# Will this change to a Trainium2 kernel pass its check?

The kernel runs 3 model parts in a row (beit, dsv2, gptneo) on the 8 cores of one Trainium2 chip. It is written with Tile and Bass and kept as a source tree under src/, which a build step joins into one file. The check builds it, runs it in the instruction-level simulator with the race detector on, and compares the outputs with a reference. The source before the change passes.

## The change

~~~diff
--- a/src/beit/mlp.py
+++ b/src/beit/mlp.py
@@ -1,22 +1,27 @@
 from concourse import mybir
+from src.beit.config import TILES
 from src.common.consts import first_column
 from src.common.order import NUMBER
 from src.common.sems import RING
 ACT = mybir.ActivationFunctionType
 UP, DOWN = (1, 2, 4, 5), (0, 3, 6, 7)
 def landing(t):
-    return t.hall0, t.hall1
+    return t.hall0, t.hall1, t.hall2, t.hall3
 def up(nc, arena, c, t, s):
     b = first_column("beit_b_up")
     load = NUMBER["beit.wup"]
     nc.tensor.wait_ge(s.ring[load % RING], 16 * (load // RING + 1))
-    for k in range(4):
-        for m in range(4):
-            mm = nc.tensor.matmul(arena.bank(UP[m]), t.wup[:, k, m * 128:(m + 1) * 128], t.hall0[:, :, k, :], start=k == 0, stop=False)
-    mm.then_inc(s.pe, 1)
+    *first, last = zip(TILES, landing(t))
+    for p, (tiles, hall) in enumerate(first):
+        for i, k in enumerate(tiles):
+            for m in range(4):
+                mm = nc.tensor.matmul(arena.bank(UP[m]), t.wup[:, k, m * 128:(m + 1) * 128], hall[:, :, i, :], start=p == i == 0, stop=False)
+        if p == 0:
+            mm.then_inc(s.pe, 1)
+    tiles, hall = last
     for m in range(4):
-        for k in range(4, 8):
-            mm = nc.tensor.matmul(arena.bank(UP[m]), t.wup[:, k, m * 128:(m + 1) * 128], t.hall1[:, :, k - 4, :], start=False, stop=k == 7)
+        for i, k in enumerate(tiles):
+            mm = nc.tensor.matmul(arena.bank(UP[m]), t.wup[:, k, m * 128:(m + 1) * 128], hall[:, :, i, :], start=False, stop=i == 1)
         mm.then_inc(s.pe, 1)
         nc.scalar.wait_ge(s.pe, m + 2)
         nc.scalar.activation(t.hid[:, m, :], arena.bank(UP[m]), ACT.Gelu_apprx_tanh, bias=c.cols_a[:, b + m:b + m + 1],
--- a/src/beit/out_proj.py
+++ b/src/beit/out_proj.py
@@ -67,9 +67,8 @@
     nc.tensor.wait_ge(s.dve, dve + 3)
     for p in range(2):
         turn(nc, arena.bank16((7, 3)[p]), (t.hn[:, k * 128:(k + 1) * 128] for k in (2 * p, 2 * p + 1)), c.eye).then_inc(s.pe, 1)
-    for p in range(4):
+    for p, hs in enumerate((t.hs0, t.hs1, t.hs2, t.hs3)):
         tp, on_dve = arena.bank16((7, 3)[p % 2]), p % 2
-        hs = (t.hs0, t.hs1)[p // 2][:, 2 * on_dve:2 * on_dve + 2, :]
         (nc.scalar, nc.vector)[on_dve].wait_ge(s.pe, pe + 2 + on_dve)
         for i, j in enumerate(TILES[p]):
             n, k = j // 4, j % 4
--- a/src/beit/plan.py
+++ b/src/beit/plan.py
@@ -21,11 +21,15 @@
     "beit.lsa": ("up", 1024, [128, 512], BF16),
     "beit.bor": ("up", 2048, [1, 1024], BF16),
     "beit.lsr": ("up", 4096, [1, 1024], BF16),
-    "beit.hs0": ("act", 8192, [128, 4, 64], BF16),
-    "beit.hs1": ("act", 8704, [128, 4, 64], BF16),
+    "beit.hs0": ("act", 8192, [128, 2, 64], BF16),
+    "beit.hs1": ("act", 8448, [128, 2, 64], BF16),
+    "beit.hs2": ("act", 8704, [128, 2, 64], BF16),
+    "beit.hs3": ("act", 8960, [128, 2, 64], BF16),
     "beit.x1bT": ("act", 9216, [128, 8, 64], F32),
-    "beit.hall0": ("up", 10240, [128, 8, 4, 64], BF16),
-    "beit.hall1": ("up", 14336, [128, 8, 4, 64], BF16),
+    "beit.hall0": ("up", 10240, [128, 8, 2, 64], BF16),
+    "beit.hall1": ("up", 12288, [128, 8, 2, 64], BF16),
+    "beit.hall2": ("up", 14336, [128, 8, 2, 64], BF16),
+    "beit.hall3": ("up", 16384, [128, 8, 2, 64], BF16),
     "beit.yall0": ("up", 18432, [128, 8, 2, 64], BF16),
     "beit.yall1": ("up", 20480, [128, 8, 2, 64], BF16),
     "beit.yall2": ("up", 22528, [128, 8, 2, 64], BF16),
--- a/src/beit/stages.py
+++ b/src/beit/stages.py
@@ -60,11 +60,10 @@
 def feed_forward(k):
     nc, tc, arena, c, s, t = k.nc, k.tc, k.arena, k.c, k.s, k.b
     land = [t.mixr, *mlp.landing(t), t.yall0, t.yall1, t.yall2, t.yall3, *dsv2.landing(k), k.d.rall, k.d.wkv]
-    with tc.collective(replica_groups=EVERY, shared_outs=[x[:] for x in land], sems=13) as cc:
+    with tc.collective(replica_groups=EVERY, shared_outs=[x[:] for x in land], sems=15) as cc:
         scatter(cc, 0, t.mixr[:], t.mixT[:], "R p (S c) -> S p R c")
         own_rows(k)
         vectors(k)
-        dsv2.rank(k)
         dsv2.fold_query(k)
         done = {}
         with tc.tile_critical(name="beit_out", done=done):
@@ -74,15 +73,16 @@
             at = out_proj.project(nc, arena, c, t, s)
             warm(nc, arena, c, 6, 12)
             at = out_proj.norm(nc, arena, c, t, s, at)
-            done.update({mark: [x[:]] for back, x in ((1, t.hs0), (0, t.hs1)) for mark in ((s.act, at[1] - back), (s.dve, at[2] - back))})
+            done.update({(s.act, at[1] - 1): [t.hs0[:]], (s.dve, at[2] - 1): [t.hs1[:]], (s.act, at[1]): [t.hs2[:]], (s.dve, at[2]): [t.hs3[:]]})
             at = out_proj.turn_residual(nc, arena, c, t, s, at)
             settle(done, s, at, [t.mixr, t.wo, t.lsa, t.bor, t.x1, t.stats, t.aggr, t.small, t.hn, t.x1bT, t.bls, c.eye, c.eye32, c.halves, c.ones,
                                  c.cols_a, c.eps6, *[arena.banks[i] for i in (0, 2, 3, 4, 5, 6, 7)]])
-        for p, (dst, src) in enumerate(zip(mlp.landing(t), (t.hs0, t.hs1))):
-            gather(cc, 1 + p, flat(dst), src[:].rearrange("p k c -> p (k c)"), hold=p == 1)
+        for p, (dst, src) in enumerate(zip(mlp.landing(t), (t.hs0, t.hs1, t.hs2, t.hs3))):
+            gather(cc, (1, 2, 13, 14)[p], flat(dst), src[:].rearrange("p k c -> p (k c)"), hold=p == 3)
         dsv2.tables(k)
         dsv2.fold_own(k)
         gather(cc, 12, k.d.wkv[:], k.d.wkvs[:])
+        dsv2.rank(k)
         done = {}
         with tc.tile_critical(name="beit_mlp", done=done):
             nc.scalar.preload_act_table_set("gelu_apprx_tanh_and_others")
--- a/src/dsv2/routing.py
+++ b/src/dsv2/routing.py
@@ -5,34 +5,32 @@
 LEAST = 32
 def constants(nc, t):
     nc.gpsimd.iota(t.lane[:], [[0, 1]], base=1, channel_multiplier=1, allow_small_or_imprecise_dtypes=True)
-def rank(nc, arena, c, t, s):
-    gates = arena.bank(1, 384)
+def gates(nc, arena, c, t, s):
     landed(nc.tensor, s, "dsv2.grow")
-    nc.tensor.matmul(gates, c.ones[0:1, :], t.grow[:], start=True, stop=True).then_inc(s.pe, 1)
+    nc.tensor.matmul(arena.bank(1, 384), c.ones[0:1, :], t.grow[:], start=True, stop=True).then_inc(s.pe, 1)
     nc.vector.wait_ge(s.pe, 1)
-    nc.vector.tensor_scalar(t.some[:], gates, 0.0, None, ALU.not_equal).then_inc(s.dve, 1)
-    nc.vector.tensor_copy(t.gates[:], gates).then_inc(s.dve, 1)
+    nc.vector.tensor_copy(t.gates[:], arena.bank(1, 384)).then_inc(s.dve, 1)
+def rank(nc, t, s):
+    nc.vector.tensor_scalar(t.some[:], t.gates[:], 0.0, None, ALU.not_equal).then_inc(s.dve, 1)
     nc.vector.wait_ge(s.dve, 1)
     for a in range(3):
         tile = t.some[:, a * 128:a * 128 + 128]
         nc.vector.tensor_tensor_scan(t.rank[:, a * 128:a * 128 + 128], tile, tile, 0.0, ALU.add, ALU.max).then_inc(s.dve, 1)
-    nc.vector.wait_ge(s.dve, 5)
+    nc.vector.wait_ge(s.dve, 4)
     nc.vector.tensor_reduce(t.most[:], t.rank[:, 127:384:128], mybir.AxisListType.X, ALU.max).then_inc(s.dve, 1)
     nc.vector.scalar_tensor_tensor(t.st[:], t.rank[:], t.lane[:], t.some[:], ALU.is_equal, ALU.mult).then_inc(s.dve, 1)
-    nc.vector.wait_ge(s.dve, 6)
+    nc.vector.wait_ge(s.dve, 5)
     nc.vector.tensor_scalar(t.count[:], t.most[:], float(LEAST), None, ALU.max).then_inc(s.dve, 1)
-    return 1, 0, 8, 0
-def columns(nc, t, s):
+    return 0, 0, 7, 0
+def columns(nc, arena, c, t, s):
+    tp = arena.bank16(1)
+    turn(nc, tp, (t.st[:, a * 128:a * 128 + 128] for a in range(3)), c.eye).then_inc(s.pe, 1)
+    nc.vector.wait_ge(s.pe, 1)
+    nc.vector.tensor_copy(t.sel[:].rearrange("p a n -> p (a n)"), tp[:, 0:384]).then_inc(s.dve, 1)
+    nc.tensor.wait_ge(s.dve, 1)
     n = nc.tensor.value_load(t.count[0:1, 0:1], min_val=LEAST, max_val=128)
     one, three = nc.tensor.shape_register(0), nc.tensor.shape_register(1)
     nc.tensor.move_shape([one, three], [[(1, n)], [(1, n), (128, 3)]])
     nc.tensor.nop().then_inc(s.pe, 1)
-    return one, three
-def select(nc, arena, c, t, s, at):
-    pe, act, dve, pool = at
-    tp = arena.bank16(1)
-    turn(nc, tp, (t.st[:, a * 128:a * 128 + 128] for a in range(3)), c.eye).then_inc(s.pe, 1)
-    nc.vector.wait_ge(s.pe, pe + 1)
-    nc.vector.tensor_copy(t.sel[:].rearrange("p a n -> p (a n)"), tp[:, 0:384]).then_inc(s.dve, 1)
-    return pe + 1, act, dve + 1, pool
+    return (2, 0, 1, 0), (one, three)
 
--- a/src/dsv2/start.py
+++ b/src/dsv2/start.py
@@ -19,19 +19,19 @@
 def rank(k):
     s, t, done = k.s, k.d, {}
     with k.tc.tile_critical(name="dsv2_rank", done=done):
-        at = routing.rank(k.nc, k.arena, k.c, t, s)
-        settle(done, s, at, [t.grow, t.some, t.rank, t.most, t.count, t.lane, t.gates, t.st, k.c.ones, k.arena.banks[1]])
+        at = routing.rank(k.nc, t, s)
+        settle(done, s, at, [t.some, t.rank, t.most, t.count, t.lane, t.gates, t.st])
 def columns(k):
-    s, done = k.s, {}
+    s, t, done = k.s, k.d, {}
     with k.tc.tile_critical(name="dsv2_columns", done=done):
-        k.slots = routing.columns(k.nc, k.d, s)
-        done[(s.pe, 1)] = [k.d.count[:]]
+        at, k.slots = routing.columns(k.nc, k.arena, k.c, t, s)
+        settle(done, s, at, [t.count, t.st, t.sel, k.c.eye, k.arena.banks[1]])
 def tables(k):
     s, t, done = k.s, k.d, {}
     with k.tc.tile_critical(name="dsv2_tables", done=done):
+        routing.gates(k.nc, k.arena, k.c, t, s)
         at = weights.tables(k.nc, k.arena, k.c, t, s, config.SCALE, k.on_dve)
-        at = routing.select(k.nc, k.arena, k.c, t, s, at)
-        settle(done, s, at, [t.cs, t.cst, t.kcs, t.tab, t.town, t.qtab, t.st, t.sel, k.c.eye, k.c.ones, *[k.arena.banks[i] for i in (1, 6, 7)]])
+        settle(done, s, at, [t.cs, t.cst, t.kcs, t.tab, t.town, t.qtab, t.grow, t.gates, k.c.eye, k.c.ones, *[k.arena.banks[i] for i in (1, 6, 7)]])
 def landing(k):
     return k.d.hT0, k.d.hT1, k.d.hT2, k.d.hT3
 
--- a/src/dsv2/weights.py
+++ b/src/dsv2/weights.py
@@ -48,18 +48,18 @@
     nc.vector.tensor_copy(t.cs[:, :, 96:128], sin)
     nc.vector.tensor_scalar(t.cs[:, :, 64:96], sin, -1.0, None, ALU.mult).then_inc(s.dve, 1)
     out = arena.bank16(7)
-    nc.tensor.wait_ge(s.dve, 1)
+    nc.tensor.wait_ge(s.dve, 2)
     turn(nc, out, (t.cs[:, i, :] for i in range(3)), c.eye).then_inc(s.pe, 1)
     warm(nc, arena, c, 6, 8)
-    nc.vector.wait_ge(s.pe, 1)
+    nc.vector.wait_ge(s.pe, 2)
     nc.vector.tensor_copy(t.tab[:].rearrange("c (p i) -> c i p", i=3), out[:, 0:384].rearrange("c (i p) -> c i p", i=3)).then_inc(s.dve, 1)
-    nc.vector.wait_ge(s.dve, 2)
+    nc.vector.wait_ge(s.dve, 3)
     nc.vector.tensor_copy(t.town[:], t.tab[:, bass.ds((pid * 64 + 256) % 384, 64)]).then_inc(s.dve, 1)
-    nc.tensor.wait_ge(s.dve, 3)
+    nc.tensor.wait_ge(s.dve, 4)
     own = arena.bank16(7)[0:64, 384:512]
     nc.tensor.transpose(own, t.town[:], c.eye[:]).then_inc(s.pe, 1)
     nc.vector.tensor_scalar(t.qtab[:], t.tab[:], scale, None, ALU.mult)
-    nc.vector.wait_ge(s.pe, 2)
+    nc.vector.wait_ge(s.pe, 3)
     nc.vector.tensor_copy(t.kcs[:], own).then_inc(s.dve, 1)
-    return 2, 0, 4, 0
+    return 3, 0, 5, 0
 
~~~

## Review

The first question is which files and lines of src/ name the routing, rank, columns, tables, slots and gates pieces that the change moves.

~~~text
$ grep -rnE 'dsv2\.(rank|columns|tables|fold|landing)|k\.slots|start\.|routing\.|\.gates|\.grow|t\.some|t\.sel\b|d\.sel\b|t\.st\b|d\.st\b' src
src/common/order.py:3:    "beit.wo", "beit.bor", "beit.lsr", "dsv2.cos", "dsv2.sin", "dsv2.grow", "dsv2.lift", "dsv2.wqr", "dsv2.wg0",
src/beit/stages.py:28:    routing.constants(nc, d)
src/beit/stages.py:33:        done.update({(s.dve, 2): [t.sel[:], c.eye[:]], (s.dve, 4): [d.mine[:]]})
src/beit/stages.py:45:        done.update({(s.pe, 1): [t.sel[:], t.x[:], k.arena.banks[5][:]], (s.pool, 1): []})
src/beit/stages.py:62:    land = [t.mixr, *mlp.landing(t), t.yall0, t.yall1, t.yall2, t.yall3, *dsv2.landing(k), k.d.rall, k.d.wkv]
src/beit/stages.py:67:        dsv2.rank(k)
src/beit/stages.py:68:        dsv2.fold_query(k)
src/beit/stages.py:83:        dsv2.tables(k)
src/beit/stages.py:84:        dsv2.fold_own(k)
src/beit/stages.py:101:        for p, (dst, src) in enumerate(zip(dsv2.landing(k), finish.parts(t))):
src/beit/stages.py:116:    arena, t, s, done, pieces = k.arena, k.b, k.s, {}, dsv2.landing(k)
src/beit/plan.py:49:    "beit.sel": ("act", 7168, [128, 4, 64], BF16),
src/beit/out_proj.py:17:    nc.vector.memset(t.sel[:], 0.0).then_inc(s.dve, 1)
src/beit/out_proj.py:19:    nc.vector.tensor_copy(t.sel[:, bass.ds(pid // 2, 1), :], c.eye[:, bass.ds(pid % 2 * 64, 64)].unsqueeze(1)).then_inc(s.dve, 1)
src/beit/out_proj.py:22:        mm = accumulate(nc, arena.banks[5][64 * n:64 * n + 64, :], ((t.sel[:, i, :], t.x[:, i, n * 512:(n + 1) * 512]) for i in range(4)))
src/dsv2/stages.py:80:        of_products = hidden.Experts(nc, arena, c, t, s, h, k.slots).run(k.tile.fill)
src/dsv2/stages.py:82:        settle(done, s, h.last(), [*hidden.landed(t), t.xr, t.xs, t.ssall, t.rstc, t.gates, t.st, t.sel, t.sils, t.hids, t.sil, t.hs, t.hT, t.hid, t.hid6,
src/dsv2/experts.py:80:                                  t.sel[:, a, :].shape_from_register(self.one), start=True, stop=True)
src/dsv2/experts.py:124:            mm = nc.tensor.matmul(out[0:n, a * 128:a * 128 + 128], t.hT[:, i % 2, a, 0:n], t.st[:, a * 128:a * 128 + 128], start=True, stop=True)
src/dsv2/experts.py:127:        self.mark("dve", nc.vector.tensor_tensor(t.hid[0:n, j, :], out[0:n, :], t.gates[0:n, :], ALU.mult), "hid", j)
src/dsv2/routing.py:10:    landed(nc.tensor, s, "dsv2.grow")
src/dsv2/routing.py:11:    nc.tensor.matmul(gates, c.ones[0:1, :], t.grow[:], start=True, stop=True).then_inc(s.pe, 1)
src/dsv2/routing.py:13:    nc.vector.tensor_scalar(t.some[:], gates, 0.0, None, ALU.not_equal).then_inc(s.dve, 1)
src/dsv2/routing.py:14:    nc.vector.tensor_copy(t.gates[:], gates).then_inc(s.dve, 1)
src/dsv2/routing.py:17:        tile = t.some[:, a * 128:a * 128 + 128]
src/dsv2/routing.py:21:    nc.vector.scalar_tensor_tensor(t.st[:], t.rank[:], t.lane[:], t.some[:], ALU.is_equal, ALU.mult).then_inc(s.dve, 1)
src/dsv2/routing.py:34:    turn(nc, tp, (t.st[:, a * 128:a * 128 + 128] for a in range(3)), c.eye).then_inc(s.pe, 1)
src/dsv2/routing.py:36:    nc.vector.tensor_copy(t.sel[:].rearrange("p a n -> p (a n)"), tp[:, 0:384]).then_inc(s.dve, 1)
src/dsv2/start.py:22:        at = routing.rank(k.nc, k.arena, k.c, t, s)
src/dsv2/start.py:23:        settle(done, s, at, [t.grow, t.some, t.rank, t.most, t.count, t.lane, t.gates, t.st, k.c.ones, k.arena.banks[1]])
src/dsv2/start.py:27:        k.slots = routing.columns(k.nc, k.d, s)
src/dsv2/start.py:33:        at = routing.select(k.nc, k.arena, k.c, t, s, at)
src/dsv2/start.py:34:        settle(done, s, at, [t.cs, t.cst, t.kcs, t.tab, t.town, t.qtab, t.st, t.sel, k.c.eye, k.c.ones, *[k.arena.banks[i] for i in (1, 6, 7)]])
src/dsv2/plan.py:23:    "dsv2.grow": ("const", 8960, [1, 384], BF16),
src/dsv2/plan.py:24:    "dsv2.gates": ("const", 5760, [128, 384], BF16),
src/dsv2/plan.py:31:    "dsv2.rank": ("up", 7680, [128, 384], F32),
src/dsv2/loads.py:21:    out["dsv2.grow"] = (t.grow[:], ins["dsv2_gates"][:, 0].unsqueeze(0), t.grow)
~~~

The grep gave the offsets of three routing tiles only. This asks at which offsets src/dsv2/plan.py places the other DSV2 tiles, which the moved rank step reads and writes later than before.

~~~text
$ cat -n src/dsv2/plan.py | sed -n '1,80p'
1	from src.common.arena import BF16, F32, I32
2	TABLE = {
3	    "dsv2.wqr": ("raw", 0, [128, 16, 384], BF16),
4	    "dsv2.wkv": ("raw", 12288, [128, 8, 576], BF16),
5	    "dsv2.wkvo": ("raw", 21504, [128, 2, 576], BF16),
6	    "dsv2.wkvs": ("raw", 23808, [128, 576], BF16),
7	    "dsv2.wqc": ("attn", 0, [128, 8, 512], BF16),
8	    "dsv2.lift": ("attn", 17408, [128, 4, 512], BF16),
9	    "dsv2.wo": ("attn", 21504, [128, 16, 256], BF16),
10	    "dsv2.wg": ("gate", 0, [128, 16, 880], BF16),
11	    "dsv2.wu": ("up", 0, [128, 16, 880], BF16),
12	    "dsv2.wd": ("down", 0, [128, 7, 2048], BF16),
13	    "dsv2.half": ("act", 2048, [128, 3, 384], F32),
14	    "dsv2.halfo": ("act", 2048, [128, 576], F32),
15	    "dsv2.gown": ("const", 9984, [128, 2], F32),
16	    "dsv2.mine": ("const", 10016, [128, 4], F32),
17	    "dsv2.qtab": ("const", 3200, [128, 384], F32),
18	    "dsv2.cs": ("const", 4736, [128, 3, 128], BF16),
19	    "dsv2.kcs": ("const", 5504, [64, 128], BF16),
20	    "dsv2.cst": ("const", 7296, [128, 2, 96], BF16),
21	    "dsv2.tab": ("const", 7680, [128, 384], BF16),
22	    "dsv2.town": ("const", 8448, [128, 64], BF16),
23	    "dsv2.grow": ("const", 8960, [1, 384], BF16),
24	    "dsv2.gates": ("const", 5760, [128, 384], BF16),
25	    "dsv2.st": ("const", 6528, [128, 384], BF16),
26	    "dsv2.sel": ("const", 4736, [128, 3, 128], BF16),
27	    "dsv2.lane": ("up", 0, [128, 1], F32),
28	    "dsv2.most": ("up", 32, [128, 1], F32),
29	    "dsv2.count": ("const", 10048, [128, 1], I32),
30	    "dsv2.some": ("up", 6144, [128, 384], F32),
31	    "dsv2.rank": ("up", 7680, [128, 384], F32),
32	    "dsv2.lsrc": ("const", 7296, [128, 5, 64], BF16),
33	    "dsv2.latn": ("const", 7936, [64, 512], BF16),
34	    "dsv2.krot": ("const", 8960, [64, 2, 64], BF16),
35	    "dsv2.ktmp": ("const", 9216, [64, 2, 64], F32),
36	    "dsv2.small": ("const", 9728, [128, 64], F32),
37	    "dsv2.hT0": ("attn", 8192, [128, 8, 2, 64], BF16),
38	    "dsv2.hT1": ("attn", 10240, [128, 8, 2, 64], BF16),
39	    "dsv2.hT2": ("attn", 12288, [128, 8, 2, 64], BF16),
40	    "dsv2.hT3": ("attn", 14336, [128, 8, 2, 64], BF16),
41	    "dsv2.rall": ("act", 0, [1, 8, 64], F32),
42	    "dsv2.rq": ("act", 2048, [128, 384], F32),
43	    "dsv2.lat": ("early", 8192, [128, 8, 5, 64], BF16),
44	    "dsv2.mix0": ("early", 13312, [128, 8, 384], BF16),
45	    "dsv2.mix1": ("early", 19456, [128, 8, 384], BF16),
46	    "dsv2.resid": ("early", 25600, [128, 6, 2, 64], BF16),
47	    "dsv2.qn": ("early", 27648, [128, 2, 384], BF16),
48	    "dsv2.qr": ("early", 29184, [128, 2, 384], BF16),
49	    "dsv2.kn": ("early", 30720, [128, 2, 384], BF16),
50	    "dsv2.v": ("early", 32256, [128, 3, 256], BF16),
51	    "dsv2.pt": ("early", 33792, [128, 2, 3, 384], BF16),
52	    "dsv2.p": ("early", 38400, [128, 3, 384], BF16),
53	    "dsv2.latv": ("act", 2048, [128, 4, 384], BF16),
54	    "dsv2.mixs0": ("act", 5120, [128, 384], BF16),
55	    "dsv2.mixs1": ("act", 5888, [128, 384], BF16),
56	    "dsv2.piece": ("early", 0, [128, 6, 2, 64], BF16),
57	    "dsv2.x2T": ("raw", 24576, [128, 2, 384], F32),
58	    "dsv2.residg": ("act", 6656, [128, 2, 384], BF16),
59	    "dsv2.xgs0": ("early", 35328, [128, 1, 256], BF16),
60	    "dsv2.xgs1": ("early", 35840, [128, 1, 256], BF16),
61	    "dsv2.xgs2": ("early", 36352, [128, 2, 128], BF16),
62	    "dsv2.sq": ("early", 36864, [128, 2, 384], BF16),
63	    "dsv2.ssrow": ("early", 38400, [1, 384], F32),
64	    "dsv2.x2n": ("act", 5376, [128, 3, 256], F32),
65	    "dsv2.x0": ("raw", 8192, [128, 8, 1, 256], BF16),
66	    "dsv2.x1": ("raw", 12288, [128, 8, 1, 256], BF16),
67	    "dsv2.x2": ("act", 0, [128, 8, 2, 128], BF16),
68	    "dsv2.xr": ("early", 0, [128, 3, 8, 2, 128], BF16),
69	    "dsv2.xs": ("early", 13312, [128, 16, 3, 128], BF16),
70	    "dsv2.ssall": ("early", 40960, [8, 384], F32),
71	    "dsv2.rstc": ("early", 27648, [128, 3], F32),
72	    "dsv2.sils": ("early", 27712, [128, 3, 176], BF16),
73	    "dsv2.hids": ("early", 28768, [128, 3, 176], BF16),
74	    "dsv2.sil": ("early", 29824, [128, 2, 384], BF16),
75	    "dsv2.hs": ("early", 31360, [128, 2, 384], BF16),
76	    "dsv2.hT": ("early", 32896, [128, 2, 3, 128], BF16),
77	    "dsv2.hid": ("act", 0, [128, 6, 384], BF16),
78	    "dsv2.hid6": ("act", 4608, [128, 384], BF16),
79	    "dsv2.ysrc0": ("early", 13312, [128, 2048], BF16),
80	    "dsv2.ysrc1": ("early", 17408, [128, 2048], BF16),
~~~

The change renumbers the hall and hs tiles in src/beit/plan.py. This asks which other BEiT tiles lie in the same bytes.

~~~text
$ cat -n src/beit/plan.py | sed -n '1,80p'
1	from src.common.arena import BF16, F32
2	TABLE = {
3	    "beit.wq": ("early", 0, [128, 8, 128], BF16),
4	    "beit.wk": ("early", 2048, [128, 8, 128], BF16),
5	    "beit.wv": ("early", 4096, [128, 8, 128], BF16),
6	    "beit.wo": ("early", 6144, [128, 8, 1024], BF16),
7	    "beit.wup": ("early", 22528, [128, 8, 512], BF16),
8	    "beit.wdn": ("early", 30720, [128, 4, 1024], BF16),
9	    "beit.hank": ("early", 38912, [128, 2, 896], BF16),
10	    "beit.x": ("down", 0, [128, 4, 1024], BF16),
11	    "beit.h": ("down", 8192, [128, 4, 1024], BF16),
12	    "beit.hT": ("down", 16384, [128, 8, 512], BF16),
13	    "beit.qT": ("down", 24576, [128, 512], BF16),
14	    "beit.kT": ("down", 25600, [128, 512], BF16),
15	    "beit.v": ("down", 26624, [128, 4, 128], BF16),
16	    "beit.mixT": ("down", 27648, [128, 512], BF16),
17	    "beit.pt": ("down", 8192, [128, 2, 4, 512], BF16),
18	    "beit.p": ("act", 2048, [128, 3, 512], BF16),
19	    "beit.x1": ("down", 16384, [128, 512], F32),
20	    "beit.hn": ("down", 18432, [128, 512], BF16),
21	    "beit.lsa": ("up", 1024, [128, 512], BF16),
22	    "beit.bor": ("up", 2048, [1, 1024], BF16),
23	    "beit.lsr": ("up", 4096, [1, 1024], BF16),
24	    "beit.hs0": ("act", 8192, [128, 4, 64], BF16),
25	    "beit.hs1": ("act", 8704, [128, 4, 64], BF16),
26	    "beit.x1bT": ("act", 9216, [128, 8, 64], F32),
27	    "beit.hall0": ("up", 10240, [128, 8, 4, 64], BF16),
28	    "beit.hall1": ("up", 14336, [128, 8, 4, 64], BF16),
29	    "beit.yall0": ("up", 18432, [128, 8, 2, 64], BF16),
30	    "beit.yall1": ("up", 20480, [128, 8, 2, 64], BF16),
31	    "beit.yall2": ("up", 22528, [128, 8, 2, 64], BF16),
32	    "beit.yall3": ("up", 24576, [128, 8, 2, 64], BF16),
33	    "beit.mixr": ("up", 26624, [128, 8, 64], BF16),
34	    "beit.ysrc0": ("down", 8192, [128, 8, 2, 64], BF16),
35	    "beit.ysrc1": ("down", 10240, [128, 8, 2, 64], BF16),
36	    "beit.ysrc2": ("down", 12288, [128, 8, 2, 64], BF16),
37	    "beit.ysrc3": ("down", 14336, [128, 8, 2, 64], BF16),
38	    "beit.hid": ("down", 24576, [128, 4, 512], BF16),
39	    "beit.y0p0": ("act", 8192, [128, 2, 64], BF16),
40	    "beit.y0p1": ("act", 8448, [128, 2, 64], BF16),
41	    "beit.y0p2": ("act", 8704, [128, 2, 64], BF16),
42	    "beit.y0p3": ("act", 8960, [128, 2, 64], BF16),
43	    "beit.yrow0": ("act", 8448, [128, 1024], BF16),
44	    "beit.yrow1": ("act", 10496, [128, 1024], BF16),
45	    "beit.yrow2": ("raw", 27648, [128, 1024], BF16),
46	    "beit.yrow3": ("const", 7296, [128, 1024], BF16),
47	    "beit.sq": ("act", 6656, [128, 8, 64], BF16),
48	    "beit.rinv": ("act", 7680, [128, 64], F32),
49	    "beit.sel": ("act", 7168, [128, 4, 64], BF16),
50	    "beit.stats": ("act", 13312, [128, 4, 2, 6], F32),
51	    "beit.aggr": ("act", 13504, [128, 4, 2], F32),
52	    "beit.small": ("act", 13568, [128, 64], F32),
53	    "beit.gb": ("act", 13856, [128, 2, 8], F32),
54	    "beit.bls": ("act", 13824, [128, 8], F32),
55	}
~~~

The TABLE in src/beit/plan.py gives byte offsets and shows the other tiles in the regions up and act. Open hazards: dsv2.sel sharing const 4736 with dsv2.cs, and collective semaphore numbering. This asks which lines of src/ define settle, semaphores, the arena, landed, gather and scatter.

~~~text
$ grep -rnE 'def (settle|landed|gather|scatter|bank|bank16|turn|warm|behind|own|load|columns|hidden|fold_query|fold_own|fill)|class |columns\(k|_release|release\(|TILES|RING' src
src/gptneo/attention.py:3:from src.common.sems import RING
src/gptneo/attention.py:30:        nc.tensor.wait_ge(s.ring[load % RING], 16 * (load // RING + 1))
src/gptneo/weights.py:3:def turn_keys(nc, arena, c, t, s, h, head, banks, free=None):
src/gptneo/loads.py:3:def loads(t, ins):
src/gptneo/qkv.py:4:from src.common.sems import RING
src/gptneo/qkv.py:10:    nc.tensor.wait_ge(s.ring[load % RING], 16 * (load // RING + 1))
src/schedule.py:13:class Kernel:
src/schedule.py:23:    def load(self, done, first, last, at=0):
src/common/warm.py:1:def warm(nc, arena, c, bank, n):
src/common/arena.py:16:class Arena:
src/common/arena.py:29:    def bank(self, i, cols=512, rows=P):
src/common/arena.py:31:    def bank16(self, i):
src/common/arena.py:33:class Names:
src/common/stream.py:2:from src.common.sems import RING
src/common/stream.py:8:        if n >= RING:
src/common/stream.py:9:            nc.sync.wait_ge(s.ring[n % RING], 16 * (n // RING))
src/common/stream.py:10:        nc.sync.dma_start(dst, src, **cap).then_inc(s.ring[n % RING], 16)
src/common/stream.py:14:def landed(engine, s, *names):
src/common/stream.py:16:        engine.wait_ge(s.ring[NUMBER[name] % RING], 16 * (NUMBER[name] // RING + 1))
src/common/stream.py:17:def behind(nc, x):
src/common/stream.py:19:def own(nc, s, done, pairs, tensor, at):
src/common/counts.py:1:class Counts:
src/common/consts.py:48:def load_columns(nc, c, s, ins):
src/common/consts.py:54:def load_first(nc, c, s, ins):
src/common/consts.py:57:def turn_columns(nc, arena, c, s, group, bank):
src/common/exchange.py:6:def gather(cc, n, dst, src, pattern="R p c -> S p R c", hold=False):
src/common/exchange.py:9:def scatter(cc, n, dst, src, pattern="R p S c -> S p R c"):
src/common/sems.py:1:RING = 24
src/common/sems.py:2:class Sems:
src/common/sems.py:8:        self.ring = [tc.alloc_semaphore(f"ring{i}") for i in range(RING)]
src/common/sems.py:9:def settle(done, s, at, tensors):
src/common/pe.py:6:def turn(nc, out, blocks, eye):
src/beit/stages.py:39:def own_rows(k):
src/beit/config.py:2:TILES = (0, 1), (2, 3), (4, 5), (6, 7)
src/beit/norm_in.py:5:from src.common.sems import RING
src/beit/norm_in.py:14:    nc.vector.wait_ge(s.ring[load % RING], 16 * (load // RING + 1))
src/beit/norm_in.py:24:        nc.scalar.wait_ge(s.ring[load % RING], 16 * (load // RING + 1))
src/beit/mlp.py:4:from src.common.sems import RING
src/beit/mlp.py:12:    nc.tensor.wait_ge(s.ring[load % RING], 16 * (load // RING + 1))
src/beit/mlp.py:28:    nc.tensor.wait_ge(s.ring[load % RING], 16 * (load // RING + 1))
(104 lines in all)
~~~

The diff renumbers semaphore counts in src/dsv2/weights.py. This asks where tables sits, what precedes its first wait on the vector and tensor semaphores, and what it reads.

~~~text
$ cat -n src/dsv2/weights.py | sed -n '1,66p'
1	import concourse.bass as bass
2	from concourse import mybir
3	from src.common.consts import first_column
4	from src.common.order import NUMBER
5	from src.common.pe import turn
6	from src.common.warm import warm
7	from src.common.sems import RING
8	ALU = mybir.AluOpType
9	ACT = mybir.ActivationFunctionType
10	def fold_query(nc, c, t, s):
11	    g = first_column("dsv2_g_a")
12	    load = NUMBER["dsv2.wqr"]
13	    for engine in (nc.scalar, nc.vector):
14	        engine.wait_ge(s.ring[load % RING], 16 * (load // RING + 1))
15	    for k in range(8):
16	        half = t.half[:, k % 3, :]
17	        if k >= 3:
18	            nc.scalar.wait_ge(s.dve, k - 2)
19	        nc.scalar.activation(half, t.wqr[:, k, :], ACT.Copy, scale=c.cols_b[:, g + k:g + k + 1]).then_inc(s.act, 1)
20	        nc.vector.wait_ge(s.act, k + 1)
21	        nc.vector.scalar_tensor_tensor(t.wqc[:, k, :].rearrange("p (h c) -> p h c", h=2)[:, :, 0:192],
22	                                       t.wqr[:, 8 + k, :].rearrange("p (h c) -> p h c", h=2), c.cols_b[:, g + 8 + k:g + 9 + k],
23	                                       half.rearrange("p (h c) -> p h c", h=2), ALU.mult, ALU.add).then_inc(s.dve, 1)
24	    w = t.wqc[:, :, :].rearrange("p k (h c) -> p k h c", h=2)
25	    nc.vector.wait_ge(s.dve, 8)
26	    nc.vector.tensor_copy(w[:, :, :, 192:224], w[:, :, :, 160:192])
27	    nc.vector.tensor_copy(w[:, :, :, 224:256], w[:, :, :, 128:160]).then_inc(s.dve, 1)
28	    return 0, 8, 9, 0
29	def fold_own(nc, c, t, s, pid):
30	    g = first_column("dsv2_g_a")
31	    gains = c.cols_b[:, g:g + 16].rearrange("p (n k) -> p n k", n=2)
32	    nc.vector.tensor_copy(t.gown[:].unsqueeze(2), gains[:, :, bass.ds(pid, 1)]).then_inc(s.dve, 1)
33	    for engine in (nc.scalar, nc.vector):
34	        engine.wait_ge(s.own, 32)
35	    nc.scalar.wait_ge(s.dve, 1)
36	    nc.scalar.activation(t.halfo[:], t.wkvo[:, 0, :], ACT.Copy, scale=t.gown[:, 0:1]).then_inc(s.act, 1)
37	    nc.vector.wait_ge(s.dve, 1)
38	    nc.vector.wait_ge(s.act, 1)
39	    nc.vector.scalar_tensor_tensor(t.wkvs[:], t.wkvo[:, 1, :], t.gown[:, 1:2], t.halfo[:], ALU.mult, ALU.add).then_inc(s.dve, 1)
40	    return 0, 1, 2, 0
41	def tables(nc, arena, c, t, s, scale, pid):
42	    for name in ("cos", "sin"):
43	        load = NUMBER["dsv2." + name]
44	        nc.vector.wait_ge(s.ring[load % RING], 16 * (load // RING + 1))
45	    warm(nc, arena, c, 6, 3)
46	    cos, sin = (t.cst[:, n, :].rearrange("p (i c) -> p i c", i=3) for n in range(2))
47	    nc.vector.tensor_copy(t.cs[:, :, 0:64].rearrange("p i (d c) -> p i d c", d=2), cos.unsqueeze(2).broadcast_to([128, 3, 2, 32]))
48	    nc.vector.tensor_copy(t.cs[:, :, 96:128], sin)
49	    nc.vector.tensor_scalar(t.cs[:, :, 64:96], sin, -1.0, None, ALU.mult).then_inc(s.dve, 1)
50	    out = arena.bank16(7)
51	    nc.tensor.wait_ge(s.dve, 1)
52	    turn(nc, out, (t.cs[:, i, :] for i in range(3)), c.eye).then_inc(s.pe, 1)
53	    warm(nc, arena, c, 6, 8)
54	    nc.vector.wait_ge(s.pe, 1)
55	    nc.vector.tensor_copy(t.tab[:].rearrange("c (p i) -> c i p", i=3), out[:, 0:384].rearrange("c (i p) -> c i p", i=3)).then_inc(s.dve, 1)
56	    nc.vector.wait_ge(s.dve, 2)
57	    nc.vector.tensor_copy(t.town[:], t.tab[:, bass.ds((pid * 64 + 256) % 384, 64)]).then_inc(s.dve, 1)
58	    nc.tensor.wait_ge(s.dve, 3)
59	    own = arena.bank16(7)[0:64, 384:512]
60	    nc.tensor.transpose(own, t.town[:], c.eye[:]).then_inc(s.pe, 1)
61	    nc.vector.tensor_scalar(t.qtab[:], t.tab[:], scale, None, ALU.mult)
62	    nc.vector.wait_ge(s.pe, 2)
63	    nc.vector.tensor_copy(t.kcs[:], own).then_inc(s.dve, 1)
64	    return 2, 0, 4, 0
~~~

The first grep named src/dsv2/start.py as the wrapper of rank, columns and tables. This asks how each critical block there is bounded and what fold_query and fold_own hold.

~~~text
$ cat -n src/dsv2/start.py | sed -n '1,60p'
1	import concourse.bass as bass
2	from src.common.sems import settle
3	from src.dsv2 import config, routing, weights
4	def choose(k):
5	    nc, s, t = k.nc, k.s, k.d
6	    nc.vector.memset(t.mine[:], 0.0).then_inc(s.dve, 1)
7	    nc.vector.wait_ge(s.dve, 3)
8	    nc.vector.memset(t.mine[:, bass.ds(k.on_dve % 4, 1)], 1.0).then_inc(s.dve, 1)
9	def fold_own(k):
10	    s, t, done = k.s, k.d, {}
11	    with k.tc.tile_critical(name="dsv2_fold", done=done):
12	        at = weights.fold_own(k.nc, k.c, t, s, k.on_dve)
13	        settle(done, s, at, [t.gown, t.halfo, t.wkvo, t.wkvs, k.c.cols_b])
14	def fold_query(k):
15	    s, t, done = k.s, k.d, {}
16	    with k.tc.tile_critical(name="dsv2_fold_q", done=done):
17	        at = weights.fold_query(k.nc, k.c, t, s)
18	        settle(done, s, at, [t.half, t.wqr, t.wqc, k.c.cols_b])
19	def rank(k):
20	    s, t, done = k.s, k.d, {}
21	    with k.tc.tile_critical(name="dsv2_rank", done=done):
22	        at = routing.rank(k.nc, k.arena, k.c, t, s)
23	        settle(done, s, at, [t.grow, t.some, t.rank, t.most, t.count, t.lane, t.gates, t.st, k.c.ones, k.arena.banks[1]])
24	def columns(k):
25	    s, done = k.s, {}
26	    with k.tc.tile_critical(name="dsv2_columns", done=done):
27	        k.slots = routing.columns(k.nc, k.d, s)
28	        done[(s.pe, 1)] = [k.d.count[:]]
29	def tables(k):
30	    s, t, done = k.s, k.d, {}
31	    with k.tc.tile_critical(name="dsv2_tables", done=done):
32	        at = weights.tables(k.nc, k.arena, k.c, t, s, config.SCALE, k.on_dve)
33	        at = routing.select(k.nc, k.arena, k.c, t, s, at)
34	        settle(done, s, at, [t.cs, t.cst, t.kcs, t.tab, t.town, t.qtab, t.st, t.sel, k.c.eye, k.c.ones, *[k.arena.banks[i] for i in (1, 6, 7)]])
35	def landing(k):
36	    return k.d.hT0, k.d.hT1, k.d.hT2, k.d.hT3
~~~

The file src/common/order.py was shown by its third line only. This asks in what order the loads are numbered.

~~~text
$ cat -n src/common/order.py | sed -n '1,30p'
1	ORDER = (
2	    "beit.x0", "beit.x1", "beit.x2", "beit.x3", "beit.wq", "beit.wk", "beit.wv", "beit.hank0", "beit.hank1",
3	    "beit.wo", "beit.bor", "beit.lsr", "dsv2.cos", "dsv2.sin", "dsv2.grow", "dsv2.lift", "dsv2.wqr", "dsv2.wg0",
4	    "beit.wup", "beit.wdn",
5	    "dsv2.sg1",
6	    "gptneo.k0", "gptneo.k1", "dsv2.wo", "dsv2.su1",
7	    "dsv2.wu0", "dsv2.wg1", "dsv2.wu1", "dsv2.wg2", "dsv2.wu2", "dsv2.wd0", "dsv2.wd1", "dsv2.wd2", "dsv2.wd3",
8	    "gptneo.wq", "gptneo.wk", "gptneo.wv",
9	    "gptneo.v0", "gptneo.v1", "gptneo.wo0", "gptneo.wo1",
10	)
11	BESIDE, SHORT = ("gptneo.wo0", "gptneo.wo1"), 1024
12	NUMBER = {name: n for n, name in enumerate(ORDER)}
~~~

The load numbers put grow at 14 and wup at 18. This asks which pages of docs/ describe critical blocks, collectives and the overlap of tiles placed at fixed offsets.

~~~text
$ grep -rnE 'tile_critical|done=|block_collective|collective\(|alloc_sbuf_tensor_at|max.*semaphore|sems=' docs
(library or docs, not printed)
~~~

The grep over docs pointed to docs/trainium-docs/programming-models/02-tile.md, lines 118 to 160, for critical blocks with done marks and aliases. This asks what an engine waits for at entry, and what rules order aliases and left-out tensors.

~~~text
$ cat -n docs/trainium-docs/programming-models/02-tile.md | sed -n '116,176p'
(library or docs, not printed)
~~~

The tables of src/beit/plan.py show the same bytes for several act tiles, and the change moves the halls. This asks how src/beit/mlp.py counts its increments after the first halls, for the old source.

~~~text
$ cat -n src/beit/mlp.py | sed -n '1,60p'
1	from concourse import mybir
2	from src.common.consts import first_column
3	from src.common.order import NUMBER
4	from src.common.sems import RING
5	ACT = mybir.ActivationFunctionType
6	UP, DOWN = (1, 2, 4, 5), (0, 3, 6, 7)
7	def landing(t):
8	    return t.hall0, t.hall1
9	def up(nc, arena, c, t, s):
10	    b = first_column("beit_b_up")
11	    load = NUMBER["beit.wup"]
12	    nc.tensor.wait_ge(s.ring[load % RING], 16 * (load // RING + 1))
13	    for k in range(4):
14	        for m in range(4):
15	            mm = nc.tensor.matmul(arena.bank(UP[m]), t.wup[:, k, m * 128:(m + 1) * 128], t.hall0[:, :, k, :], start=k == 0, stop=False)
16	    mm.then_inc(s.pe, 1)
17	    for m in range(4):
18	        for k in range(4, 8):
19	            mm = nc.tensor.matmul(arena.bank(UP[m]), t.wup[:, k, m * 128:(m + 1) * 128], t.hall1[:, :, k - 4, :], start=False, stop=k == 7)
20	        mm.then_inc(s.pe, 1)
21	        nc.scalar.wait_ge(s.pe, m + 2)
22	        nc.scalar.activation(t.hid[:, m, :], arena.bank(UP[m]), ACT.Gelu_apprx_tanh, bias=c.cols_a[:, b + m:b + m + 1],
23	                             scale=1.0).then_inc(s.act, 1)
24	    return 5, 4, 0, 0
25	def down(nc, arena, t, s, at):
26	    pe, act, dve, pool = at
27	    load = NUMBER["beit.wdn"]
28	    nc.tensor.wait_ge(s.ring[load % RING], 16 * (load // RING + 1))
29	    order = [(f, k) for part in (range(3), (3,)) for f in range(2) for k in part] + [(f, k) for f in range(2, 8) for k in range(4)]
30	    for f, k in order:
31	        out = arena.bank(DOWN[f % 4])
32	        if f >= 4 and k == 0:
33	            nc.tensor.wait_ge(s.act, act + f - 3)
34	        if f == 0:
35	            nc.tensor.wait_ge(s.act, act - 3 + k)
36	        mm = nc.tensor.matmul(out, t.wdn[:, k, f * 128:(f + 1) * 128], t.hid[:, k, :], start=k == 0, stop=k == 3)
37	        if k < 3:
38	            continue
39	        mm.then_inc(s.pe, 1)
40	        dst, src = getattr(t, f"ysrc{f // 2}")[:, :, f % 2, :], out.rearrange("p (s t) -> p s t", s=8)
41	        nc.scalar.wait_ge(s.pe, pe + f + 1)
42	        nc.scalar.copy(dst, src).then_inc(s.act, 1)
43	    return pe + 8, act + 8, dve, pool
~~~

The done marks of hs0 to hs3 in the change rest on the counts that src/beit/out_proj.py returns. This asks where norm ends and in what order turn and the copies to the hs tiles increment.

~~~text
$ cat -n src/beit/out_proj.py | sed -n '28,107p'
28	    spread(nc, arena, c, 3, t.lsr).then_inc(s.pe, 1)
29	    nc.vector.tensor_tensor(t.bls[:], c.cols_a[:, bd:bd + 8], c.cols_a[:, ls:ls + 8], ALU.mult).then_inc(s.dve, 1)
30	    nc.scalar.wait_ge(s.pe, 1)
31	    nc.scalar.copy(t.lsa[:], arena.bank(3)).then_inc(s.act, 1)
32	    return 1, 1, 1, 0
33	def project(nc, arena, c, t, s):
34	    load = NUMBER["beit.wo"]
35	    nc.tensor.wait_ge(s.ring[load % RING], 16 * (load // RING + 1))
36	    spread(nc, arena, c, 4, t.bor, stop=False)
37	    for k in range(8):
38	        for n in range(2):
39	            mm = nc.tensor.matmul(arena.banks[4][64 * n:64 * n + 64, :], t.mixr[:, k, :], t.wo[:, k, n * 512:(n + 1) * 512],
40	                                  start=False, stop=k == 7)
41	        if k in (0, 7):
42	            mm.then_inc(s.pe, 1)
43	    nc.vector.wait_ge(s.pe, 2)
44	    nc.vector.tensor_tensor(t.x1[:], arena.bank(4), t.lsa[:], ALU.mult).then_inc(s.dve, 1)
45	    nc.vector.wait_ge(s.dve, 1)
46	    nc.vector.tensor_tensor(t.x1[:], t.x1[:], arena.bank(5), ALU.add).then_inc(s.dve, 1)
47	    nc.vector.wait_ge(s.dve, 2)
48	    nc.vector.bn_stats(t.stats[:, 0, 0, :], t.x1[:]).then_inc(s.dve, 1)
49	    nc.vector.wait_ge(s.dve, 3)
50	    nc.vector.bn_aggr(t.aggr[:, 0, :], t.stats[:, 0, 0, :]).then_inc(s.dve, 1)
51	    return 2, 0, 4, 0
52	def norm(nc, arena, c, t, s, at):
53	    pe, act, dve, pool = at
54	    g, b = first_column("beit_g_m"), first_column("beit_b_m")
55	    both, gap, var = arena.bank(2, 2), t.small[:, 0:1], t.small[:, 1:2]
56	    nc.tensor.wait_ge(s.dve, dve)
57	    nc.tensor.matmul(both, c.halves[:], t.aggr[:, 0, :], start=True, stop=True).then_inc(s.pe, 1)
58	    warm(nc, arena, c, 6, 5)
59	    nc.vector.wait_ge(s.pe, pe + 1)
60	    nc.vector.tensor_tensor(gap, t.aggr[:, 0, 0:1], both[:, 0:1], ALU.subtract).then_inc(s.dve, 1)
61	    nc.vector.wait_ge(s.dve, dve + 1)
62	    nc.vector.scalar_tensor_tensor(var, gap, gap, both[:, 1:2], ALU.mult, ALU.add).then_inc(s.dve, 1)
63	    nc.scalar.wait_ge(s.dve, dve + 2)
64	    inv_root(nc, s, act, var, var, c.eps6[:])
65	    nc.vector.wait_ge(s.act, act + 2)
66	    nc.vector.tensor_scalar(t.hn[:], t.x1[:], both[:, 0:1], var, ALU.subtract, ALU.mult).then_inc(s.dve, 1)
67	    nc.tensor.wait_ge(s.dve, dve + 3)
68	    for p in range(2):
69	        turn(nc, arena.bank16((7, 3)[p]), (t.hn[:, k * 128:(k + 1) * 128] for k in (2 * p, 2 * p + 1)), c.eye).then_inc(s.pe, 1)
70	    for p in range(4):
71	        tp, on_dve = arena.bank16((7, 3)[p % 2]), p % 2
72	        hs = (t.hs0, t.hs1)[p // 2][:, 2 * on_dve:2 * on_dve + 2, :]
73	        (nc.scalar, nc.vector)[on_dve].wait_ge(s.pe, pe + 2 + on_dve)
74	        for i, j in enumerate(TILES[p]):
75	            n, k = j // 4, j % 4
76	            src = tp[:, k % 2 * 128 + n * 64:k % 2 * 128 + n * 64 + 64]
77	            gain, bias = c.cols_a[:, g + j:g + j + 1], c.cols_a[:, b + j:b + j + 1]
78	            if on_dve:
79	                last = nc.vector.tensor_scalar(hs[:, i, :], src, gain, bias, ALU.mult, ALU.add)
80	            else:
81	                last = nc.scalar.activation(hs[:, i, :], src, ACT.Identity, bias=bias, scale=gain)
82	        last.then_inc((s.act, s.dve)[on_dve], 1)
83	    return pe + 3, act + 4, dve + 5, pool
84	def turn_residual(nc, arena, c, t, s, at):
85	    pe, act, dve, pool = at
86	    xt = arena.bank(0)
87	    turn(nc, xt, (t.x1[:, k * 128:(k + 1) * 128] for k in range(4)), c.eye32).then_inc(s.pe, 1)
88	    nc.vector.wait_ge(s.pe, pe + 1)
89	    nc.vector.tensor_tensor(t.x1bT[:].rearrange("p (n k) t -> p k n t", n=2), xt.rearrange("p (k n t) -> p k n t", k=4, n=2),
90	                            t.bls[:].rearrange("p (n k) -> p k n", n=2).unsqueeze(3).broadcast_to([128, 4, 2, 64]), ALU.add).then_inc(s.dve, 1)
91	    return pe + 1, act, dve + 1, pool
~~~

The counts in src/beit/out_proj.py end at act 4 and dve 5 past norm's start, the copies adding two increments on each engine, and up sums to 5 increments of s.pe. The lines so far leave open where dsv2_columns runs, as k.slots is used in src/dsv2/stages.py. This asks what surrounds it and who holds bank 1 there.

~~~text
$ cat -n src/dsv2/stages.py | sed -n '11,88p'
11	from src.dsv2 import down as out_sums, experts as hidden, finish as total, latents, lift, out_proj, query
12	from src.gptneo import stages as gptneo
13	def attention(k):
14	    nc, tc, arena, c, s, t = k.nc, k.tc, k.arena, k.c, k.s, k.d
15	    with tc.collective(replica_groups=EVERY, shared_outs=[x[:] for x in (t.lat, t.mix0, t.mix1)], sems=3) as cc:
16	        done = {}
17	        with tc.tile_critical(name="dsv2_entry", done=done):
18	            nc.sync.wait_ge(s.pe, 5)
19	            k.load(done, "gptneo.k0", "dsv2.su1")
20	            warm(nc, arena, c, 1, 3)
21	            at = latents.norm(nc, arena, c, t, s)
22	            query.piece(nc, arena, t, 0)
23	            query.piece(nc, arena, t, 1)
24	            at = latents.turn(nc, arena, c, t, s, at)
25	            done[(s.dve, at[2])] = [t.lsrc[:], arena.banks[0][:], arena.banks[7][:]]
26	            query.piece(nc, arena, t, 2)
27	            at = query.roots(nc, arena, c, t, s, at)
28	            done[(s.dve, at[2])] = [arena.banks[3][:]]
29	            at = query.last_piece(nc, arena, t, s, at)
30	            settle(done, s, at, [t.wqc, t.latn, t.ktmp, t.krot, t.kcs, t.small, *landing(k), t.rall, t.rq, t.qn, t.qr, t.qtab,
31	                                 c.eye, c.ones, c.ones32, c.cols_b, c.eps6, *[arena.banks[i] for i in (1, 2, 4, 5)]])
32	        gather(cc, 2, beit.flat(t.lat), t.lsrc[:].rearrange("p k c -> p (k c)"))
33	        beit.rows(k)
34	        done = {}
35	        with tc.tile_critical(name="dsv2_own", done=done):
36	            at = out_proj.own(nc, t, s)
37	            settle(done, s, at, [t.resid, t.piece, t.mine, *landing(k)])
38	        done = {}
39	        with tc.tile_critical(name="dsv2_mix", done=done):
40	            warm(nc, arena, c, 1, 4)
41	            at = lift.run(nc, arena, c, t, s)
42	            at, left = mix.run(nc, arena, c, t, s, at)
43	            for n, x in enumerate(mix.sent(t)):
44	                finish(done, (s.act, left[2 * n + 1]), x)
45	            settle(done, s, at, [t.lat, t.latv, t.lift, t.kn, t.v, t.qn, t.qr, t.p, t.pt, t.small,
46	                                 c.eye, c.ones, c.mask, *arena.banks])
47	        for n, (dst, src) in enumerate(zip((t.mix0, t.mix1), mix.sent(t))):
48	            gather(cc, n, dst[:], src[:])
49	        gptneo.keys(k)
50	        columns(k)
51	def experts(k):
52	    nc, tc, arena, c, s, t = k.nc, k.tc, k.arena, k.c, k.s, k.d
53	    with tc.collective(replica_groups=EVERY, shared_outs=[x[:] for x in (*hidden.landed(t), t.ssall)], sems=4) as cc:
54	        done = {}
55	        with tc.tile_critical(name="dsv2_out", done=done):
56	            warm(nc, arena, c, 5, 8)
57	            at = out_proj.run(nc, arena, c, t, s)
58	            done.update({(s.dve, 2): [t.xgs0[:]], (s.dve, 3): [t.xgs1[:]], (s.dve, 6): [t.xgs2[:]], (s.dve, 7): [t.x2T[:]]})
59	            settle(done, s, at, [t.wo, t.mix0, t.mix1, t.resid, t.residg, c.cols_b, c.ones, c.eye,
60	                                 *[arena.banks[i] for i in (0, 1, 4, 5)]])
61	        for n, (dst, src) in enumerate(zip(hidden.landed(t), out_proj.sent(t))):
62	            gather(cc, n, beit.flat(dst), src[:].rearrange("p k c -> p (k c)"))
63	        done = {}
64	        with tc.tile_critical(name="dsv2_ss", done=done):
65	            at = out_proj.squares(nc, arena, c, t, s)
66	            done[(s.dve, 2)] = [t.x2T[:]]
67	            settle(done, s, at, [t.sq, t.ssrow, c.ones, c.eye, arena.banks[2], arena.banks[3]])
68	        gather(cc, 3, t.ssall[:], t.ssrow[:], "R p c -> S (R p) c")
69	    done = {}
70	    with tc.tile_critical(name="dsv2_x2rows", done=done):
71	        at = total.residual_rows(nc, arena, c, t, s)
72	        settle(done, s, at, [t.x2T, t.x2n, c.eye32, arena.banks[5], arena.banks[6]])
73	    nc.gpsimd.memset(k.g.oall[:], 0.0)
74	    done, h = {}, Counts(s)
75	    k.tile = out_sums.Rows(nc, arena, t, s, None, 0)
76	    with tc.tile_critical(name="dsv2_up", done=done):
77	        stream.behind(nc, t.x0[:])
78	        k.load(done, "dsv2.wu0", "gptneo.wv")
79	        warm(nc, arena, c, 7, 3)
80	        of_products = hidden.Experts(nc, arena, c, t, s, h, k.slots).run(k.tile.fill)
81	        finish(done, of_products, t.wg, t.wu, t.xs)
82	        settle(done, s, h.last(), [*hidden.landed(t), t.xr, t.xs, t.ssall, t.rstc, t.gates, t.st, t.sel, t.sils, t.hids, t.sil, t.hs, t.hT, t.hid, t.hid6,
83	                                   t.wd, c.ones, c.eye, c.ones32, c.eps6, *arena.banks])
84	@contextmanager
85	def sums(k):
86	    t, g = k.d, k.g
87	    land = [*landed(t), t.y16all, t.y1all0, t.y1all1, t.y1all2, t.y1all3, g.oall]
88	    with k.tc.collective(replica_groups=EVERY, shared_outs=[x[:] for x in land], sems=10) as cc:
~~~

No numeric limit for 15 collective semaphores appeared. With that bound weighed as open, does the check agree that bytes, counts and orders survive the change?

## Verdict

1. The change splits hs and hall in four, moves rank behind the wkv gather, puts the gate broadcast in tables and the transpose of st in columns.
2. Bytes: the four halls fill up 10240 to 18432, where yall0 starts. rank ends at 7680 + 1536 = 9216, below them. The hs tiles end at 8960 + 256 = 9216, where x1bT starts. sel and cs share const 4736, now in different sections; at the edges of a section with done=, Tile orders accesses to differently named alloc_sbuf_tensor_at tensors that share bytes (02-tile.md).
3. hs marks: out_proj.py copies p = 0, 2 on scalar and 1, 3 on vector, so the marks at-1 and at match each writer.
4. Counts: up gives 1 + 4 = 5 and scalar waits m + 2. tables gives pe 3, dve 5, each wait on s.pe and s.dve shifted by one. rank gives dve 7. columns gives pe 2, dve 1. For a semaphore listed in done=, Tile raises the section's own wait_ge values by what it had counted when the section began (02-tile.md).
5. The grow wait on ring 14 is next met by load 38, issued after the experts; SP passes a later PE count first (dsv2/stages.py line 18).
6. Weighing most: 15 semaphores against a limit whose value was not printed. It stays open and is likely large enough. The change likely passes.

Forecast: passes.

## The check

~~~text
tile_stack_beit_dsv2_gptneo.py: 48 modules, 2089 lines
Relative error of output 0 in the simulator: 3.510e-03
Relative error of output 1 in the simulator: 5.961e-03
Relative error of output 2 in the simulator: 6.558e-03
1 passed
~~~

## What the pass rests on

The check printed 1 passed, with relative errors of at most 6.558e-03, so the limit on 15 semaphores did not refuse the kernel. The waits in tables that gates shifted by one are the likeliest load-bearing part. This asks how they stand in the changed src/dsv2/weights.py.

~~~text
$ grep -rnE 'wait_ge|then_inc|bank16|return' src/dsv2/weights.py
14:        engine.wait_ge(s.ring[load % RING], 16 * (load // RING + 1))
18:            nc.scalar.wait_ge(s.dve, k - 2)
19:        nc.scalar.activation(half, t.wqr[:, k, :], ACT.Copy, scale=c.cols_b[:, g + k:g + k + 1]).then_inc(s.act, 1)
20:        nc.vector.wait_ge(s.act, k + 1)
23:                                       half.rearrange("p (h c) -> p h c", h=2), ALU.mult, ALU.add).then_inc(s.dve, 1)
25:    nc.vector.wait_ge(s.dve, 8)
27:    nc.vector.tensor_copy(w[:, :, :, 224:256], w[:, :, :, 128:160]).then_inc(s.dve, 1)
28:    return 0, 8, 9, 0
32:    nc.vector.tensor_copy(t.gown[:].unsqueeze(2), gains[:, :, bass.ds(pid, 1)]).then_inc(s.dve, 1)
34:        engine.wait_ge(s.own, 32)
35:    nc.scalar.wait_ge(s.dve, 1)
36:    nc.scalar.activation(t.halfo[:], t.wkvo[:, 0, :], ACT.Copy, scale=t.gown[:, 0:1]).then_inc(s.act, 1)
37:    nc.vector.wait_ge(s.dve, 1)
38:    nc.vector.wait_ge(s.act, 1)
39:    nc.vector.scalar_tensor_tensor(t.wkvs[:], t.wkvo[:, 1, :], t.gown[:, 1:2], t.halfo[:], ALU.mult, ALU.add).then_inc(s.dve, 1)
40:    return 0, 1, 2, 0
44:        nc.vector.wait_ge(s.ring[load % RING], 16 * (load // RING + 1))
49:    nc.vector.tensor_scalar(t.cs[:, :, 64:96], sin, -1.0, None, ALU.mult).then_inc(s.dve, 1)
50:    out = arena.bank16(7)
51:    nc.tensor.wait_ge(s.dve, 2)
52:    turn(nc, out, (t.cs[:, i, :] for i in range(3)), c.eye).then_inc(s.pe, 1)
54:    nc.vector.wait_ge(s.pe, 2)
55:    nc.vector.tensor_copy(t.tab[:].rearrange("c (p i) -> c i p", i=3), out[:, 0:384].rearrange("c (i p) -> c i p", i=3)).then_inc(s.dve, 1)
56:    nc.vector.wait_ge(s.dve, 3)
57:    nc.vector.tensor_copy(t.town[:], t.tab[:, bass.ds((pid * 64 + 256) % 384, 64)]).then_inc(s.dve, 1)
58:    nc.tensor.wait_ge(s.dve, 4)
59:    own = arena.bank16(7)[0:64, 384:512]
60:    nc.tensor.transpose(own, t.town[:], c.eye[:]).then_inc(s.pe, 1)
62:    nc.vector.wait_ge(s.pe, 3)
63:    nc.vector.tensor_copy(t.kcs[:], own).then_inc(s.dve, 1)
64:    return 3, 0, 5, 0
~~~

The same passed run leaves open how a lost order on a PSUM bank would be reported. This asks which users of bank 7 stand ahead of tables in src and so leave earlier bytes there.

~~~text
$ grep -rnE '\(7, 3\)|bank(16)?\(7|banks\[7\]|0, 3, 6, 7' src
src/gptneo/stages.py:56:        finish(done, of_vn, t.vn, t.rst, arena.banks[7])
src/gptneo/stages.py:78:    return [k.g.xb, k.c.eye32, k.arena.banks[6], k.arena.banks[7]]
src/gptneo/stages.py:83:        settle(done, s, h.last(), [t.oall, t.os, t.o, k.c.eye, arena.banks[6], arena.banks[7]])
src/gptneo/attention.py:28:    tp, share, out = arena.bank16(5)[:, 0:32], arena.bank(7, 32), arena.bank(6, 32)
src/gptneo/out_proj.py:20:    return arena.bank(6, 128), arena.bank(7, 128)
src/beit/mlp.py:7:UP, DOWN = (1, 2, 4, 5), (0, 3, 6, 7)
src/beit/finish.py:27:        col = nc.tensor.matmul(arena.bank(7, 1, rows=64), t.sq[:, k, :], c.ones[:, 0:1], start=k == 0, stop=k == 7)
src/beit/finish.py:42:    inv_root(nc, s, 2, r, arena.bank(7, 1, rows=64), c.eps6[0:64, :], 1.0 / 1024)
src/beit/out_proj.py:69:        turn(nc, arena.bank16((7, 3)[p]), (t.hn[:, k * 128:(k + 1) * 128] for k in (2 * p, 2 * p + 1)), c.eye).then_inc(s.pe, 1)
src/beit/out_proj.py:71:        tp, on_dve = arena.bank16((7, 3)[p % 2]), p % 2
src/dsv2/stages.py:25:            done[(s.dve, at[2])] = [t.lsrc[:], arena.banks[0][:], arena.banks[7][:]]
src/dsv2/latents.py:36:    tp = arena.bank16(7)
src/dsv2/weights.py:50:    out = arena.bank16(7)
src/dsv2/weights.py:59:    own = arena.bank16(7)[0:64, 384:512]
~~~

The changed src/dsv2/weights.py holds the vector wait on pe 2 at line 54 between the turn at line 52 and the copy at line 55; bank 7 was written earlier at src/beit/out_proj.py line 69. What happens with the old number 1 there, which the gates matmul already supplies?

In tables, the gates matmul now makes the first increment of s.pe, so the turn of cs into bank 7 makes the second. The vector wait at src/dsv2/weights.py line 54 must therefore ask for 2. With the old value 1 it is met by the gates matmul, before the turn, and the vector copy into tab reads bank 7 while nothing orders it behind the tensor engine's write. The later waits on dve 4 and pe 3 keep their counts, so nothing should hang; the race detector should stop the kernel.

~~~diff
--- a/src/dsv2/weights.py
+++ b/src/dsv2/weights.py
@@ -51,7 +51,7 @@
     nc.tensor.wait_ge(s.dve, 2)
     turn(nc, out, (t.cs[:, i, :] for i in range(3)), c.eye).then_inc(s.pe, 1)
     warm(nc, arena, c, 6, 8)
-    nc.vector.wait_ge(s.pe, 2)
+    nc.vector.wait_ge(s.pe, 1)
     nc.vector.tensor_copy(t.tab[:].rearrange("c (p i) -> c i p", i=3), out[:, 0:384].rearrange("c (i p) -> c i p", i=3)).then_inc(s.dve, 1)
     nc.vector.wait_ge(s.dve, 3)
     nc.vector.tensor_copy(t.town[:], t.tab[:, bass.ds((pid * 64 + 256) % 384, 64)]).then_inc(s.dve, 1)
~~~

Data race: the race detector should raise RaceCondition on PSUM bank 7, between the tensor engine's turn of cs at line 52 and the vector copy into tab at line 55 of src/dsv2/weights.py.

~~~text
tile_stack_beit_dsv2_gptneo.py: 48 modules, 2089 lines
E   concourse.bass_interp.WorkerRaceCondition: Worker process crashed during simulation: 1 (exit code 1), 2 (exit code 1), 3 (exit code 1), 4 (exit code 1), 5 (exit code 1), 6 (exit code 1), 7 (exit code 1), 8 (exit code 1)
E   Worker 1 raised bass_rust.PsumBankConflict: PSUM bank conflict (core 0): DVE READ(bank7) and the earlier PE WRITE(bank7) both use PSUM bank 7, partitions 0-31, and nothing orders them: the earlier instruction is PE instruction #257 and engine DVE is only synchronized with PE instructions through #251. Two engines may not access one 2048-byte PSUM bank within the same 32-partition quadrant at the same time, reads included and whether or not their bytes overlap (here partitions 0-127 on PE and 0-127 on DVE): the bank is one single-ported RAM per partition and the hardware does not arbitrate. On trn2 the NEFF runs to completion and NRT reports TRAINIUM_NC_ERROR_TYPE_PSUM_COLLISION (NRT_EXEC_COMPLETED_WITH_ERR, code 1004), a colliding read can return corrupted data and a colliding Activation or DVE write is mostly dropped; measured for every pairing of a PE write, an Activation read or write and a DVE read or write in one block, clean across quadrants and across banks. Order the two with a semaphore wait, or put them on different banks. (neuron-cc's scheduler fences such pairs, in a 
E   Prior Instruction I-1017 :  PE Matmult out=[dt.bfloat16@bank7_set+256:[[1024, 128], [1, 128]]] in=[dt.bfloat16@timed_kernel/const.eye_94_set:[[128, 128], [1, 128]], dt.bfloat16@timed_kernel/dsv2.cs_179_set+256:[[384, 128], [1, 128]]] start_tensor_calc=True stop_tensor_calc=True is_transpose=True tile_size=(128, 128) tile_position=(0, 0)  update:S[pe]++1 layer=timed_kernel
E   Current Instruction I-1027 : DVE TensorCopy wait:S[Pool_88]>=14 out=[dt.bfloat16@timed_kernel/dsv2.tab_182_set:[[384, 128], [1, 3], [3, 128]]] in=[dt.bfloat16@bank7_set:[[1024, 128], [1, 384]]]  update:S[dve]++1 layer=timed_kernel
E   Prior WRITE AP: PhysicalAccessPattern(ap=[[1024, 128], [1, 128]], offset=256, dtype=dt.bfloat16, dynamic_ap_info=None, memref='bank7', memsetref='bank7_set', shape_register=None, bass_ap=None)
E   Current READ AP: PhysicalAccessPattern(ap=[[1024, 128], [1, 384]], offset=0, dtype=dt.bfloat16, dynamic_ap_info=None, memref='bank7', memsetref='bank7_set', shape_register=None, bass_ap=None)
E   Prior Instruction Traceback:
E     File "test_sim_stack_beit_dsv2_gptneo.py", line 1161, in test_tile_stack_beit_dsv2_gptneo
E       _rtest()
E     File "test_sim_stack_beit_dsv2_gptneo.py", line 867, in test_tile_stack_beit_dsv2_gptneo
E       _ret = tile_stack_beit_dsv2_gptneo_kernel(tc, ins, outs)
E     File "src/main.py:6, in tile_stack_beit_dsv2_gptneo_kernel
E       schedule__run(tc, ins, outs)
E     File "src/schedule.py:33, in schedule__run
E       beit_stages__feed_forward(k)
E     File "src/beit/stages.py:82, in beit_stages__feed_forward
E       dsv2_start__tables(k)
E     File "src/dsv2/start.py:33, in dsv2_start__tables
E       at = dsv2_weights__tables(k.nc, k.arena, k.c, t, s, dsv2_config__SCALE, k.on_dve)
E     File "src/dsv2/weights.py:52, in dsv2_weights__tables
E       common_pe__turn(nc, out, (t.cs[:, i, :] for i in range(3)), c.eye).then_inc(s.pe, 1)
E     File "src/common/pe.py:10, in common_pe__turn
E       last = nc.tensor.transpose(out[0:block.shape[1], at:at + rows], block, eye[0:rows, 0:rows])
E   Current Instruction Traceback:
E     File "test_sim_stack_beit_dsv2_gptneo.py", line 1161, in test_tile_stack_beit_dsv2_gptneo
E       _rtest()
E     File "test_sim_stack_beit_dsv2_gptneo.py", line 867, in test_tile_stack_beit_dsv2_gptneo
E       _ret = tile_stack_beit_dsv2_gptneo_kernel(tc, ins, outs)
E     File "src/main.py:6, in tile_stack_beit_dsv2_gptneo_kernel
E       schedule__run(tc, ins, outs)
E     File "src/schedule.py:33, in schedule__run
E       beit_stages__feed_forward(k)
E     File "src/beit/stages.py:82, in beit_stages__feed_forward
E       dsv2_start__tables(k)
E     File "src/dsv2/start.py:33, in dsv2_start__tables
E       at = dsv2_weights__tables(k.nc, k.arena, k.c, t, s, dsv2_config__SCALE, k.on_dve)
E     File "src/dsv2/weights.py:55, in dsv2_weights__tables
E       nc.vector.tensor_copy(t.tab[:].rearrange("c (p i) -> c i p", i=3), out[:, 0:384].rearrange("c (i p) -> c i p", i=3)).then_inc(s.dve, 1)
E   (The other workers' errors are in this exception's `raised`, and on stderr.)
1 failed
~~~

## Why

In src/dsv2/weights.py, tables keeps the vector copy into dsv2.tab (line 55) behind the tensor engine's turn of dsv2.cs into PSUM bank 7 (line 52) by a wait on s.pe. In the changed section the gates matmul makes the first increment of s.pe and the turn the second, so line 54 asks for 2. The changed kernel passed; with that one number set back to 1, worker 1 raised PsumBankConflict: nothing ordered DVE's read of bank 7 behind the PE write of line 52. The runs isolate this wait; they do not isolate the split halls, the moved rank or the 15 semaphores.

The copy held where its wait asked for the s.pe count that the turn reaches, 1 before the change and 2 after it, and failed where the increment of gates alone met the wait.

Read before the verdict: src/dsv2/plan.py:1-80, src/beit/plan.py:1-80, src/dsv2/weights.py:1-66, src/dsv2/start.py:1-60, src/common/order.py:1-30, docs/trainium-docs/programming-models/02-tile.md:116-176, src/beit/mlp.py:1-60, src/beit/out_proj.py:28-107, src/dsv2/stages.py:11-88.
